# Will this change to a Trainium2 kernel pass its check?

The kernel runs 3 model parts in a row (gptneo, difft, gpt2xl) on the 8 cores of one Trainium2 chip. It is written with Tile and Bass and kept as a source tree under src/, which a build step joins into one file. The check builds it, runs it in the instruction-level simulator with the race detector on, and compares the outputs with a reference. The source before the change passes.

## The change

~~~diff
--- a/src/common/stream.py
+++ b/src/common/stream.py
@@ -1,5 +1,4 @@
 from concourse import mybir
-from src.common.ctx import LAST
 RING = 16
 DEPTH = 8
 ROW = 1024
@@ -42,7 +41,7 @@
         self.k, self.lists, self.ring, self.weights = k, {}, Ring(k.tc), {}
     def add(self, name, *sources, turned=False):
         self.lists[name] = sources, turned
-    def issue(self, name, gated=False):
+    def issue(self, name, fast=False, after=None):
         nc, a = self.k.nc, self.k.arena
         tiles, at, each = [], 0, None
         sources, turned = self.lists.pop(name)
@@ -58,7 +57,7 @@
                 else:
                     transfers += [(nc.sync, *t) for t in cut(tile, src, p, kt, at, col)]
                 col += wide
-            self.ring.send([tile], transfers, turned or gated, LAST["pe"] if gated else None)
+            self.ring.send([tile], transfers, turned or fast, after)
             tiles.append(tile)
             at += kt
         self.weights[name] = Weight(tiles, each)
--- a/src/gpt2xl/cache.py
+++ b/src/gpt2xl/cache.py
@@ -1,24 +1,18 @@
-from src.common.ctx import LAST
 from src.common.world import BF16
 from src.gpt2xl.config import DH, HEADS, PAIRS, SEQS
 from src.gpt2xl.plan import P
 HALF = SEQS // 2
-HEADS_EACH = 8
-def slices(k, t, src, at):
-    for h in range(0, src.shape[1], HEADS_EACH):
-        end = min(h + HEADS_EACH, src.shape[1])
-        yield k.nc.sync, t[:, at + h : at + end, :], src[:, h:end, :]
-def load_keys(k, ring, gated=False):
+def load_keys(k, ring, after):
     for half in range(2):
         src = k.ins[P + "k_past"][half * HALF : (half + 1) * HALF].rearrange("b h s e -> s (b h) e")
         t = k.arena.new(f"x_k{half}")
-        ring.send([t], list(slices(k, t, src, 0)), gated, LAST["pe"] if gated else None)
-def load_values(k, ring, gated=False):
+        ring.send([t], [(k.nc.sync, t[:], src)], True, after)
+def load_values(k, ring, after):
     t, transfers = k.arena.new("x_v"), []
     for b in range(0, SEQS, HALF):
         src = k.ins[P + "v_past"][b : b + HALF].rearrange("b h s e -> s (b h) e")
-        transfers += slices(k, t, src, b * HEADS)
-    ring.send([t], transfers, gated, LAST["pe"] if gated else None)
+        transfers.append((k.nc.sync, t[:, b * HEADS : (b + HALF) * HEADS, :], src))
+    ring.send([t], transfers, True, after)
 def heads_of(j, b):
     at = b * HEADS + 2 * j
     return slice(at, at + (2 if j < PAIRS - 1 else 1))
--- a/src/order.py
+++ b/src/order.py
@@ -3,13 +3,13 @@
 d.load
 gA.stat gA.norm
 gA.qkv*2 gA.attn*1 gB.stat*1 gA.qkv*1 gA.attn*1 gA.qkv*1 gB.stat*2 gA.qkv*2 gA.attn*1 gB.stat
-+g_wo +g_wup
++g_wo +x_k +g_wup
 vec.turn gA.attn*1 gB.norm*5 gA.attn*1 gB.norm*5 gA.attn gB.norm
 g.own d.const
 gA.wo
 """
 REST = """
-+x_k
++x_v
 gB.qkv*2 gB.attn*1 gB.qkv*1 gA.mid*2
 gB.attn*1 gB.qkv*1 gA.mid gB.qkv x.cache*3
 gB.attn*2 gA.up*2
@@ -17,28 +17,28 @@
 gB.attn*1 gA.up*2 gB.attn*1 gA.up*2 gB.attn*1 gA.up*2 gB.attn
 gB.wo
 gA.up*6 x.cache*3 gB.mid*1
-gA.up gB.mid*1 gA.down*1 gB.mid gA.down*2
-+x_v
-gA.down
+gA.up gB.mid*1 gA.down*1 gB.mid gA.down
 x.cache
 gB.up*4 gA.fin*2
 +d_wqkv +d_wo
 gB.up*2 gA.fin gB.up*6 dA.qkv*1 gB.up*2 dA.qkv gB.up
-+d_wgu
++d_wgu +d_wdown
 dA.attn*1 gB.down*1 gA.rows*1 dA.attn*1 gB.down*1 gA.rows dA.attn*1 gB.down*1 dA.attn gB.down*1 dA.wo gB.down
 gC.down*2 dA.mid*1
 gC.down*1 dA.mid gC.down
-+d_wdown +x_wqkv
 gB.fin*2 gB.fin dA.up*2 gC.fin*2 dA.up gC.fin dA.down
-dB.qkv*2 dA.fin dB.attn*1 dB.qkv dA.rows dB.attn*1 dC.qkv*1 dB.attn*1 dC.qkv gB.rows
-+x_wo +x_wup x.bias
+dB.qkv*1
++x_wqkv +x_wo
+dB.qkv*1 dA.fin dB.attn*1 dB.qkv dA.rows dB.attn*1 dC.qkv*1 dB.attn*1 dC.qkv gB.rows
+x.bias
 dC.attn*1 dB.attn*1 gC.rows x.qkv*1 dC.attn*1 dB.attn dC.attn*1
 dB.wo x.qkv dC.attn
 dC.wo
-+x_wdown
 x.attn*2 dB.mid*1 x.attn*1 dB.mid x.attn*2 dC.mid*1 x.attn*1
 dC.mid x.attn
-x.wo dB.up
+x.wo dB.up*1
++x_wup +x_wdown
+dB.up
 dC.up
 dB.down*3 x.up*1 dB.down x.up
 dC.down
@@ -47,5 +47,6 @@
 x.fin
 """
 TEXTS = (START, REST)
-GATED = {"g_wdown", "x_v", "d_wqkv", "d_wo"}
+GATED = {"g_wdown", "d_wqkv", "d_wo", "d_wgu", "d_wdown", "x_wqkv", "x_wo", "x_wup", "x_wdown"}
+FAST = GATED | {"g_wo"}
 
--- a/src/stages.py
+++ b/src/stages.py
@@ -1,4 +1,5 @@
-from src.order import GATED
+from src.common.ctx import LAST
+from src.order import FAST, GATED
 from src.difft import attention as d_attention
 from src.difft import enter as d_enter
 from src.difft import finish as d_finish
@@ -83,7 +84,8 @@
         return x_mlp.down(k)
     if what == "fin":
         return x_mlp.finish(k)
-def load(k, stream, tile, gated):
+def load(k, stream, tile):
+    after = LAST["pe"] if tile in GATED else None
     if tile == "g_x01":
         return g_norm.load(k, stream.ring, range(2))
     if tile == "g_x234":
@@ -93,14 +95,14 @@
     if tile == "g_xown":
         return g_norm.load_own(k)
     if tile == "x_k":
-        return x_cache.load_keys(k, stream.ring, gated)
+        return x_cache.load_keys(k, stream.ring, after)
     if tile == "x_v":
-        return x_cache.load_values(k, stream.ring, gated)
-    return stream.issue(tile, gated)
+        return x_cache.load_values(k, stream.ring, after)
+    return stream.issue(tile, tile in FAST, after)
 def make(k, stream):
     def stage(name):
         if name[0] == "+":
-            return once(lambda: load(k, stream, name[1:], name[1:] in GATED))
+            return once(lambda: load(k, stream, name[1:]))
         head, what = name.split(".")
         if head == "vec":
             return once(lambda: (k.vec.turn(0), k.vec.turn(1)))
~~~

## Review

The change moves weight and cache loads in src/order.py, splits gating into FAST and GATED, and sends each half of x_k and of x_v in one transfer. What do Ring.send, cut and Stream.issue in src/common/stream.py do with a tile, a fast flag and an after instruction?

~~~text
$ cat -n src/common/stream.py | sed -n '1,80p'
1	from concourse import mybir
2	from src.common.ctx import LAST
3	RING = 16
4	DEPTH = 8
5	ROW = 1024
6	class Weight:
7	    def __init__(self, tiles, each):
8	        self.tiles, self.each = tiles, each
9	    def __call__(self, kt):
10	        return self.tiles[kt // self.each][:, kt % self.each, :]
11	def rows(name, shape, dtype, dies, pieces=1):
12	    p, kt, c = shape
13	    each = -(-kt // pieces)
14	    return {f"{name}.{i}": ([p, min(each, kt - i * each), c], dtype, f"+{name}", dies) for i in range(pieces)}
15	class Ring:
16	    def __init__(self, tc):
17	        self.tc, self.turn, self.slot = tc, 0, 0
18	        self.fast = [tc.alloc_semaphore(f"fast{i}") for i in range(RING)]
19	        self.paced = [tc.alloc_semaphore(f"paced{i}") for i in range(DEPTH)]
20	    def send(self, tiles, transfers, fast=False, after=None):
21	        sems, first = self.paced, self.slot
22	        if fast:
23	            sems, first = [self.fast[self.turn % RING]], 0
24	            self.turn += 1
25	        else:
26	            self.slot += len(transfers)
27	        done = {}
28	        with self.tc.tile_critical(done=done) as section:
29	            count = dict.fromkeys(range(len(sems)), 0)
30	            for i, (engine, out, src) in enumerate(transfers):
31	                s = (first + i) % len(sems)
32	                if count[s] and not fast:
33	                    engine.wait_ge(sems[s], count[s])
34	                engine.dma_start(out=out, in_=src).then_inc(sems[s], 16)
35	                count[s] += 16
36	            done |= {(sems[s], n): tiles for s, n in count.items() if n}
37	        if after is not None:
38	            wait = mybir.DependencyInfo(mybir.DependencyClass.Sync, mybir.DependencyReason.DATA)
39	            self.tc.add_manual_dep(section, after.ins.name, wait, reason="the exchanges before it have the DMA engines to themselves")
40	class Stream:
41	    def __init__(self, k):
42	        self.k, self.lists, self.ring, self.weights = k, {}, Ring(k.tc), {}
43	    def add(self, name, *sources, turned=False):
44	        self.lists[name] = sources, turned
45	    def issue(self, name, gated=False):
46	        nc, a = self.k.nc, self.k.arena
47	        tiles, at, each = [], 0, None
48	        sources, turned = self.lists.pop(name)
49	        while f"{name}.{len(tiles)}" in a.table:
50	            piece = f"{name}.{len(tiles)}"
51	            tile, (p, kt, _) = a.new(piece), a.table[piece][0]
52	            each = each or kt
53	            transfers, col = [], 0
54	            for src in sources:
55	                wide = src.shape[1]
56	                if turned:
57	                    transfers.append((nc.sync, tile[:, :, col : col + wide], src.rearrange("(p k) c -> p k c", p=p)[:, at : at + kt, :]))
58	                else:
59	                    transfers += [(nc.sync, *t) for t in cut(tile, src, p, kt, at, col)]
60	                col += wide
61	            self.ring.send([tile], transfers, turned or gated, LAST["pe"] if gated else None)
62	            tiles.append(tile)
63	            at += kt
64	        self.weights[name] = Weight(tiles, each)
65	def cut(tile, src, p, kt, at, col):
66	    wide, left = src.shape[1], src.shape[0] - at * p
67	    most = ROW // 2
68	    step = max(1, most // wide)
69	    full = min(kt, left // p)
70	    for i in range(0, full, step):
71	        n = min(step, full - i)
72	        rows = src[(at + i) * p : (at + i + n) * p, :].rearrange("(k p) c -> p k c", p=p)
73	        for c in range(0, wide, most):
74	            end = min(c + most, wide)
75	            yield tile[:, i : i + n, col + c : col + end], rows[:, :, c:end]
76	    if full < kt:
77	        rest = left - full * p
78	        for c in range(0, wide, most):
79	            end = min(c + most, wide)
80	            yield tile[:rest, full, col + c : col + end], src[(at + full) * p :, c:end]
~~~

Ring.send puts fast transfers on one of 16 semaphores by turn and slow ones on 8 paced semaphores with in-section waits. One hazard is arena sharing at the moved loads. The arena in which Stream.issue takes each tile is held in k.arena, whose table gives a shape per tile. Which files are in src, so that the arena can be found?

~~~text
$ wc -l src/*
    1 src/NAME
  206 src/build.py
   86 src/common/arena.py
    1 src/common/bass_.py
   60 src/common/colnorm.py
   23 src/common/consts.py
   25 src/common/ctx.py
   19 src/common/exchange.py
   23 src/common/order.py
   36 src/common/partial.py
    9 src/common/pipeline.py
   37 src/common/rownorm.py
   19 src/common/rows.py
   17 src/common/rsqrt.py
   10 src/common/softmax.py
   28 src/common/spread.py
   80 src/common/stream.py
   14 src/common/total.py
   27 src/common/vectors.py
   35 src/common/world.py
   48 src/difft/attention.py
    8 src/difft/config.py
   31 src/difft/enter.py
   15 src/difft/finish.py
   23 src/difft/mlp.py
   54 src/difft/plan.py
   17 src/difft/proj.py
   41 src/difft/qkv.py
   77 src/gpt2xl/attention.py
   44 src/gpt2xl/cache.py
    8 src/gpt2xl/config.py
   42 src/gpt2xl/enter.py
   61 src/gpt2xl/mlp.py
   18 src/gpt2xl/norm.py
   58 src/gpt2xl/plan.py
   33 src/gptneo/attention.py
   11 src/gptneo/config.py
   16 src/gptneo/finish.py
   24 src/gptneo/mlp.py
   52 src/gptneo/norm.py
   51 src/gptneo/plan.py
   17 src/gptneo/proj.py
   17 src/gptneo/qkv.py
    8 src/main.py
   50 src/order.py
   45 src/schedule.py
  115 src/stages.py
 1740 total
~~~

src has an arena in src/common/arena.py. How does the arena place tiles and decide which lifetimes may share bytes?

~~~text
$ cat -n src/common/arena.py | sed -n '1,80p'
1	import bisect
2	import math
3	import random
4	from concourse import mybir
5	from src.common.world import F32
6	ALIGN = 32
7	BANK = 2048
8	CAPACITY = 212_800
9	def size_of(shape, dtype, bufs):
10	    per = math.prod(shape[1:]) * mybir.dt.size(dtype)
11	    return (per + ALIGN - 1) // ALIGN * ALIGN * bufs
12	def place(rows, names):
13	    placed, out = [], {}
14	    for name in names:
15	        size, born, dies = rows[name]
16	        at = 0
17	        for off, end, b, d in placed:
18	            if b <= dies and born <= d:
19	                if off - at >= size:
20	                    break
21	                at = max(at, end)
22	        bisect.insort(placed, (at, at + size, born, dies))
23	        out[name] = at
24	    return out, max((p[1] for p in placed), default=0)
25	def pack(rows, limit=0, seeds=8, tries=1500):
26	    best = None
27	    for seed in range(1, seeds + 1):
28	        rng = random.Random(seed)
29	        names = sorted(rows, key=lambda n: ((rows[n][1] - rows[n][2]) * rng.uniform(0.7, 1.3), n))
30	        now = place(rows, names)
31	        for i in range(tries):
32	            best = now if best is None or now[1] < best[1] else best
33	            if best[1] <= limit:
34	                return best
35	            name = rng.choice([n for n in names if now[0][n] + rows[n][0] >= now[1] - BANK])
36	            at = names.index(name)
37	            trial = names[:at] + names[at + 1 :]
38	            trial.insert(rng.randrange(at + 1), name)
39	            then = place(rows, trial)
40	            if then[1] <= now[1] + 3000 * (1 - i / tries) * rng.random():
41	                names, now = trial, then
42	    return best
43	def spans(order):
44	    first, last = {"start": -1, "end": len(order)}, {"start": -1, "end": len(order)}
45	    for i, (stage, _) in enumerate(order):
46	        first.setdefault(stage, i)
47	        last[stage] = i
48	    return first, last
49	def rows_of(order, tables):
50	    first, last = spans(order)
51	    table, rows = {}, {}
52	    for part in tables:
53	        for name, (shape, dtype, born, dies, *rest) in part.items():
54	            assert name not in table, name
55	            bufs = rest[0] if rest else 1
56	            table[name] = (shape, dtype, bufs)
57	            end = max(last[d] for d in (dies if isinstance(dies, tuple) else (dies,)))
58	            rows[name] = (size_of(shape, dtype, bufs), first[born], end)
59	            assert first[born] <= end, name
60	    return table, rows
61	class Arena:
62	    def __init__(self, tc, order, tables, banks):
63	        self.tc, self.banks, self.last = tc, banks, {}
64	        self.table, rows = rows_of(order, tables)
65	        self.offsets, self.high = pack(rows, CAPACITY)
66	        assert self.high <= CAPACITY, f"arena: {self.high} bytes of {CAPACITY}"
67	    def open(self, stack):
68	        self.sb = stack.enter_context(self.tc.tile_pool(name="arena", bufs=1))
69	        self.ps = stack.enter_context(self.tc.psum_pool(name="banks", bufs=1))
70	    def new(self, name):
71	        shape, dtype, bufs = self.table[name]
72	        tile = self.sb.tile(list(shape), dtype, name=name, tag=name, bufs=bufs, offset=self.offsets[name])
73	        self.last[name] = tile
74	        return tile
75	    def get(self, name):
76	        return self.last[name] if name in self.last else self.new(name)
77	    def bank(self, group, shape, dtype):
78	        first, count, each = self.banks[group]
79	        flat = self.ps.tile([128, each * BANK // 4], F32, name=f"ps_{group}", tag=group, bufs=count, offset=first * BANK)
80	        if dtype != F32:
~~~

The arena packs tiles by stage-index lifetimes, born at the first entry of the born stage and ending at the last entry of the last dying stage, and asserts 212800 bytes; loads moved earlier lengthen lifetimes, which opens an out of memory hazard. Which sizes and lifetimes does the gpt2xl plan give to the x_ tiles?

~~~text
$ cat -n src/gpt2xl/plan.py | sed -n '1,58p'
1	from src.common import stream as st
2	from src.common.world import BF16, F32, cut
3	from src.gpt2xl.config import COLS, DH, GROUPS, HEADS, HIDDEN, KT, MT, PAD, PAIRS, PAST, SEQS, TOKENS, WIDTH
4	P = "gpt2xl_"
5	SPEC = (
6	    {P + n: cut(2, 1) for n in ("w_q", "w_k", "w_v", "w_o", "w_up")}
7	    | {P + n: cut(1, 0) for n in ("b_q", "b_k", "b_v", "b_up")}
8	    | {P + n: cut(4, 0) for n in ("k_past", "v_past")}
9	    | {P + "w_down": cut(2, 0)}
10	)
11	TILES = {
12	    "x_bqkv": ([TOKENS, 3 * COLS], F32, "x.bias", "x.qkv"),
13	    "x_bo": ([TOKENS, WIDTH], BF16, "x.bias", "x.attn"),
14	    "x_bdown": ([TOKENS, WIDTH], BF16, "x.bias", "x.up"),
15	    "x_half": ([128, 2], F32, "x.bias", "x.attn"),
16	    "x_k0": ([PAST, SEQS * HEADS // 2, DH], BF16, "+x_k", "x.cache"),
17	    "x_k1": ([PAST, SEQS * HEADS // 2, DH], BF16, "+x_k", "x.cache"),
18	    "x_kT": ([128, GROUPS, PAST], BF16, "x.cache", "x.attn"),
19	    "x_v": ([PAST, SEQS * HEADS, DH], BF16, "+x_v", "x.attn"),
20	    "x_in": ([64, WIDTH], BF16, "dA.rows", "x.attn"),
21	    "x_res": ([TOKENS, WIDTH], F32, "x.attn", "x.fin"),
22	    "x_xn": ([TOKENS, PAD], BF16, "x.qkv", "x.up"),
23	    "x_h": ([128, KT, TOKENS], BF16, "x.qkv", "x.up"),
24	    "x_ht": ([128, KT, TOKENS], F32, "x.qkv", "x.up"),
25	    "x_qkv": ([TOKENS, 3 * COLS], BF16, "x.qkv", "x.qkv"),
26	    "x_mine": ([SEQS, 3 * WIDTH + 64], BF16, "x.qkv", "x.attn"),
27	    "x_qkvT": ([128, 3, PAIRS, SEQS], BF16, "x.attn", "x.attn"),
28	    "x_q2": ([128, GROUPS, 2], BF16, "x.attn", "x.attn"),
29	    "x_qk": ([128, GROUPS], F32, "x.attn", "x.attn"),
30	    "x_sT": ([128, 2, GROUPS], F32, "x.attn", "x.attn"),
31	    "x_s": ([GROUPS, 2, PAST + 1], F32, "x.attn", "x.attn"),
32	    "x_e": ([GROUPS, 2, PAST + 1], F32, "x.attn", "x.attn"),
33	    "x_p": ([GROUPS, 2, PAST + 1], BF16, "x.attn", "x.attn"),
34	    "x_stat": ([GROUPS, 3, 2], F32, "x.attn", "x.attn"),
35	    "x_pT": ([PAST, 2, GROUPS], BF16, "x.attn", "x.attn"),
36	    "x_new": ([GROUPS, 2, DH], BF16, "x.attn", "x.attn"),
37	    "x_newv": ([128, GROUPS], F32, "x.attn", "x.attn"),
38	    "x_mixT": ([128, GROUPS], BF16, "x.attn", "x.attn"),
39	    "x_mixall": ([128, 8, GROUPS], BF16, "x.attn", "x.wo"),
40	    "x_mix": ([128, KT, TOKENS], BF16, "x.wo", "x.wo"),
41	    "x_y": ([TOKENS, COLS], BF16, "x.wo", "x.wo"),
42	    "x_yall": ([TOKENS, WIDTH], BF16, "x.wo", "x.up"),
43	    "x_hid": ([128, MT, TOKENS], BF16, "x.up", "x.down"),
44	    "x_part": ([128, KT * TOKENS], BF16, "x.down", "x.down"),
45	    "x_parts": ([128, 8, KT * TOKENS], BF16, "x.down", "x.fin"),
46	    "x_sum": ([128, KT, TOKENS], F32, "x.fin", "x.fin"),
47	    "x_out": ([TOKENS, WIDTH], BF16, "x.fin", "x.fin"),
48	}
49	TILES |= st.rows("x_wqkv", [128, KT, 3 * COLS], BF16, "x.qkv", 2)
50	TILES |= st.rows("x_wo", [128, KT, COLS], BF16, "x.wo")
51	TILES |= st.rows("x_wup", [128, KT, HIDDEN], BF16, "x.up", 2)
52	TILES |= st.rows("x_wdown", [128, MT, WIDTH], BF16, "x.down")
53	VECTORS = ("g_a", "b_a", "g_m", "b_m", "b_up")
54	def loads(stream, ins):
55	    g = lambda n: ins[P + n]
56	    stream.add("x_wqkv", g("w_q"), g("w_k"), g("w_v"))
57	    for n in ("w_o", "w_up", "w_down"):
58	        stream.add("x_" + n.replace("_", ""), g(n))
~~~

The arena's limit of 212800 bytes per partition also covers the gptneo tiles that live beside the early x_k and x_v loads. Which sizes and lifetimes does the gptneo plan give to the g tiles?

~~~text
$ cat -n src/gptneo/plan.py | sed -n '1,51p'
1	from src.common import partial, spread, stream as st
2	from src.common.world import BF16, F32, cut
3	from src.gptneo.config import CHUNKS, DH, HEADS, HIDDEN, KT, MT, NORM_PIECES, PARTS, PIECES, WIDTH
4	P = "gptneo_"
5	SPEC = {P + n: cut(2, 1) for n in ("w_q", "w_k", "w_v", "w_up")} | {P + n: cut(2, 0) for n in ("w_o", "w_down")} | {P + "b_up": cut(1, 0)}
6	VECTORS = ("b_o", "g_m", "b_m", "b_down", "b_up")
7	COLS = HEADS * DH
8	TILES = {
9	    "g_mean": ([128, 128], F32, "start", "gB.mid"),
10	    "g_xown": ([80, WIDTH], BF16, "+g_xown", "g.own"),
11	    "g_gb": ([128, 2, KT], BF16, "+g_gb", "+g_gb"),
12	    "g_gbf": ([128, 2, KT], F32, "+g_gb", "gB.norm"),
13	    "g_hT": ([128, KT, 640], BF16, "gA.norm", "gB.qkv"),
14	    "g_qT": ([128, HEADS, 640], BF16, "gA.qkv", "gB.attn"),
15	    "g_kT": ([128, HEADS, 640], BF16, "gA.qkv", "gB.attn"),
16	    "g_v": ([128, 5, COLS], BF16, "gA.qkv", "gB.attn"),
17	    "g_p": ([128, 384], BF16, "gA.attn", "gB.attn", 3),
18	    "g_pT": ([128, 384], BF16, "gA.attn", "gB.attn", 3),
19	    "g_stat": ([128, 3], F32, "gA.attn", "gB.attn", 4),
20	}
21	for n in ("g_wq", "g_wk", "g_wv"):
22	    TILES |= st.rows(n, [128, KT, COLS], BF16, "gB.qkv", 2)
23	TILES |= st.rows("g_wo", [128, HEADS, WIDTH], BF16, "gB.wo")
24	TILES |= st.rows("g_wup", [128, KT, HIDDEN], BF16, "gB.up", 4)
25	TILES |= st.rows("g_wdown", [128, MT, WIDTH], BF16, ("gB.down", "gC.down"), 4)
26	for j in range(5):
27	    s = "AB"[j >= 2]
28	    TILES[f"g_x{j}"] = ([128, WIDTH], BF16, "+g_x01" if j < 2 else "+g_x234", f"g{s}.stat")
29	    TILES[f"g_xn{j}"] = ([128, WIDTH], BF16, f"g{s}.stat", f"g{s}.norm")
30	for s, c in CHUNKS.items():
31	    n = c.name
32	    TILES |= {
33	        f"{n}_res": ([128, c.own, KT], F32, "g.own", "gA.fin" if s == "A" else ("gB.fin", "gC.fin")),
34	        f"{n}_mixT": ([128, HEADS, 8, c.blocks, 16], BF16, f"{n}.attn", f"{n}.wo"),
35	        f"{n}_x1": ([128, c.own, KT], F32, f"{n}.mid", f"{n}.mid"),
36	        f"{n}_hid": ([128, MT, 8, c.own], BF16, f"{n}.up", "gA.down" if s == "A" else ("gB.down", "gC.down")),
37	    }
38	    TILES |= partial.rows(f"{n}1", c, KT, PIECES, f"{n}.wo", f"{n}.mid")
39	    TILES |= spread.rows(n, c, KT, NORM_PIECES, f"{n}.mid", f"{n}.up")
40	for s, (c, _) in PARTS.items():
41	    n = c.name
42	    TILES |= {
43	        f"{n}_y": ([128, c.own, KT], BF16, f"{n}.fin", (f"d{s}.mid", f"{n}.rows")),
44	        f"{n}_rows": ([c.own, WIDTH], BF16, f"{n}.rows", f"{n}.rows"),
45	    }
46	    TILES |= partial.rows(f"{n}2", c, KT, PIECES, f"{n}.down", f"{n}.fin")
47	def loads(stream, ins):
48	    for n in ("w_q", "w_k", "w_v"):
49	        stream.add("g_" + n.replace("_", ""), ins[P + n], turned=True)
50	    for n in ("w_o", "w_up", "w_down"):
51	        stream.add("g_" + n.replace("_", ""), ins[P + n])
~~~

The peak of the packed arena also depends on the difft weights, of which d_wdown is now loaded earlier. Which sizes and lifetimes does the difft plan give to the d tiles?

~~~text
$ cat -n src/difft/plan.py | sed -n '1,54p'
1	from src.common import partial, spread, stream as st
2	from src.common.world import BF16, F32, cut
3	from src.difft.config import CHUNKS, DQ, DV, HIDDEN, KT, MT, PAIR, PIECES, WIDEST, WIDTH
4	P = "difft_"
5	SPEC = {P + n: cut(2, 1) for n in ("w_q", "w_k", "w_v", "w_mgate", "w_mup")} | {P + n: cut(2, 0) for n in ("w_o", "w_mdown")}
6	VECTORS = ("g_a", "g_m")
7	def every(stage):
8	    return tuple(f"d{s}.{stage}" for s in CHUNKS)
9	TILES = {
10	    "d_mean": ([128, 128], F32, "d.load", every("mid")),
11	    "d_gh": ([128, DV], F32, "d.const", every("attn")),
12	    "d_ghb": ([128, DV], BF16, "d.load", "d.const"),
13	    "d_lam": ([128, 4, DQ], BF16, "d.load", "d.const"),
14	    "d_lamx": ([128, 2, DQ], F32, "d.const", "d.const"),
15	    "d_cut": ([128, 4], F32, "d.const", every("attn")),
16	    "d_cos": ([128, 4, 48], BF16, "d.load", every("qkv")),
17	    "d_sin": ([128, 4, 48], BF16, "d.load", every("qkv")),
18	    "d_h": ([128, KT, 128], BF16, "dA.qkv", every("qkv")),
19	    "d_rope": ([128, 2, 384], F32, "dA.qkv", every("qkv")),
20	    "d_qk": ([128, 2 * PAIR, DQ], BF16, "dA.qkv", every("qkv"), 2),
21	    "d_qT": ([DQ, PAIR, 512], BF16, "dA.qkv", every("attn")),
22	    "d_kT": ([DQ, PAIR, 512], BF16, "dA.qkv", every("attn")),
23	    "d_v": ([128, 4, DV], BF16, "dA.qkv", every("attn")),
24	    "d_e": ([128, PAIR, 512], BF16, "dA.attn", every("attn"), 2),
25	    "d_p": ([128, 512], BF16, "dA.attn", every("attn"), 2),
26	    "d_pT": ([128, 512], BF16, "dA.attn", every("attn"), 2),
27	    "d_stat": ([128, PAIR, 3], F32, "dA.attn", every("attn"), 3),
28	    "d_ms": ([128, 2], F32, "dA.attn", every("attn"), 3),
29	    "d_mix": ([128, 2, DV], BF16, "dA.attn", every("attn"), 2),
30	    "d_silu": ([128, 2, WIDEST], F32, "dA.up", every("up"), 2),
31	}
32	TILES |= st.rows("d_wqkv", [128, KT, 576], BF16, every("qkv"), 2)
33	TILES |= st.rows("d_wo", [DQ, PAIR, WIDTH], BF16, every("wo"))
34	TILES |= st.rows("d_wgu", [128, KT, 2 * HIDDEN], BF16, every("up"), 2)
35	TILES |= st.rows("d_wdown", [128, MT, WIDTH], BF16, every("down"))
36	for s, c in CHUNKS.items():
37	    n = c.name
38	    TILES |= {
39	        f"{n}_mixT": ([DQ, PAIR, 8, c.blocks, 16], BF16, f"{n}.attn", f"{n}.wo"),
40	        f"{n}_x1": ([128, c.own, KT], F32, f"{n}.mid", f"{n}.fin"),
41	        f"{n}_hid": ([128, MT, c.tokens], BF16, f"{n}.up", f"{n}.down"),
42	        f"{n}_y": ([128, c.own, KT], BF16, f"{n}.fin", f"{n}.rows"),
43	        f"{n}_rows": ([c.own, WIDTH], BF16, f"{n}.rows", f"{n}.rows"),
44	    }
45	    TILES |= spread.rows(f"{n}1", c, KT, PIECES[s], f"g{s}.fin", f"{n}.qkv")
46	    TILES |= partial.rows(f"{n}1", c, KT, PIECES[s], f"{n}.wo", f"{n}.mid")
47	    TILES |= spread.rows(f"{n}2", c, KT, PIECES[s], f"{n}.mid", f"{n}.up")
48	    TILES |= partial.rows(f"{n}2", c, KT, PIECES[s], f"{n}.down", f"{n}.fin")
49	def loads(stream, ins):
50	    g = lambda n: ins[P + n]
51	    stream.add("d_wqkv", g("w_q"), g("w_k"), g("w_v"))
52	    stream.add("d_wo", g("w_o"))
53	    stream.add("d_wgu", g("w_mgate"), g("w_mup"))
54	    stream.add("d_wdown", g("w_mdown"))
~~~

The three plans give shapes by symbolic constants and lifetimes by stage, with g_wup dying at gB.up and x_k at x.cache. Which numbers do WIDTH, KT, MT, HIDDEN, COLS, HEADS and the piece counts have in gptneo?

~~~text
$ grep -rnE '^[A-Z].* = ' src
src/gptneo/config.py:2:WIDTH, KT = 2048, 16
src/gptneo/config.py:3:HEADS, DH = 2, 128
src/gptneo/config.py:4:HIDDEN, MT = 1024, 8
src/gptneo/config.py:5:EPS, SCALE = 1e-05, 0.0884
src/gptneo/config.py:6:A, B = Chunk("gA", 0, 2), Chunk("gB", 2, 3)
src/gptneo/config.py:7:CHUNKS = {"A": A, "B": B}
src/gptneo/config.py:8:PARTS = {"A": A.part("gA", 0, 2), "B": B.part("gB", 2, 2), "C": B.part("gC", 4, 1)}
src/gptneo/config.py:9:PIECES = 2
src/gptneo/config.py:10:NORM_PIECES = 2
src/gptneo/config.py:11:WHOLE = {"A": "gA", "B": "gB", "C": "gB"}
src/gptneo/mlp.py:6:AHEAD = 2
src/gptneo/plan.py:4:P = "gptneo_"
src/gptneo/plan.py:5:SPEC = {P + n: cut(2, 1) for n in ("w_q", "w_k", "w_v", "w_up")} | {P + n: cut(2, 0) for n in ("w_o", "w_down")} | {P + "b_up": cut(1, 0)}
src/gptneo/plan.py:6:VECTORS = ("b_o", "g_m", "b_m", "b_down", "b_up")
src/gptneo/plan.py:7:COLS = HEADS * DH
src/gptneo/plan.py:8:TILES = {
src/schedule.py:15:BANKS = {"mm": (0, 3, 1), "at": (3, 3, 1), "tp": (6, 2, 1)}
src/schedule.py:16:ORDERED = ({ENGINES.PE, ENGINES.Activation, ENGINES.DVE, ENGINES.SP, ENGINES.Pool}, {ENGINES.PE, ENGINES.Pool})
src/common/world.py:3:BF16, F32 = mybir.dt.bfloat16, mybir.dt.float32
src/common/world.py:4:ENGINES = mybir.EngineType
src/common/world.py:5:ACT, ALU, AX = mybir.ActivationFunctionType, mybir.AluOpType, mybir.AxisListType
src/common/world.py:6:CORES = 8
src/common/world.py:7:GROUPS = [list(range(CORES))]
src/common/world.py:8:EACH = ("core_a", "core_b", "hbm")
src/common/world.py:9:BLOCK = 128
src/common/world.py:10:OWN = BLOCK // CORES
src/common/ctx.py:2:LAST = {}
src/common/arena.py:6:ALIGN = 32
src/common/arena.py:7:BANK = 2048
src/common/arena.py:8:CAPACITY = 212_800
src/common/colnorm.py:3:WIDEST = 16 * 48
src/common/colnorm.py:4:TILES = {
src/common/stream.py:3:RING = 16
src/common/stream.py:4:DEPTH = 8
src/common/stream.py:5:ROW = 1024
src/common/consts.py:2:NEG = -1.0e30
src/common/consts.py:3:TILES = {
src/common/vectors.py:2:ROWS = 2
src/common/vectors.py:3:TILES = {f"vec_rows{i}": ([128, 128], BF16, "start", "vec.turn") for i in range(ROWS)} | {f"vec_cols{i}": ([128, 128], F32, "start", "end") for i in range(ROWS)}
src/common/exchange.py:3:GATHER = dict(repeat="R p f -> S p R f")
(80 lines in all)
~~~

Whether the arena runs out of memory stays open. Which HEADS, PAST, SEQS, GROUPS, KT and HIDDEN does src/gpt2xl/config.py set?

~~~text
$ cat -n src/gpt2xl/config.py | sed -n '1,8p'
1	WIDTH, KT, PAD = 1600, 13, 13 * 128
2	TOKENS, SEQS, HEADS, DH, PAST = 48, 6, 25, 64, 128
3	COLS, HIDDEN, MT = 200, 800, 7
4	PAIRS = 13
5	GROUPS = PAIRS * SEQS
6	EPS, SCALE = 1e-05, 0.125
7	def rows_of(kt, width=WIDTH):
8	    return min(128, width - kt * 128)
~~~

With 150 rows of 64 BF16 values, x_v takes 19200 bytes and x_k0 plus x_k1 together 19200, x_kT 78*128*2=19968. The new order makes d_wdown live with g_wdown, so the peak there decides. Which KT, HIDDEN, MT, PAIR and WIDTH does src/difft/config.py set?

~~~text
$ cat -n src/difft/config.py | sed -n '1,8p'
1	from src.common.world import Chunk
2	WIDTH, KT = 1536, 12
3	PAIR, DQ, DV = 2, 96, 192
4	HIDDEN, MT = 512, 4
5	EPS, SCALE, HEAD_GAIN, CUT = 1e-05, 0.102062073, 0.4, 0.6
6	CHUNKS = {"A": Chunk("dA", 0, 1), "B": Chunk("dB", 1, 2), "C": Chunk("dC", 3, 1)}
7	PIECES = {"A": 1, "B": 1, "C": 1}
8	WIDEST = max(c.tokens for c in CHUNKS.values())
~~~

d weights come to 13824+6144+24576+12288=56832 bytes, x_v 19200, x_kT 19968, g_wdown 8*2048*2=32768, all live at gB.down in the new order; peaks also depend on the shared tables. Which tiles and lifetimes do the files in src/common declare for norms, partials, spreads, vectors and constants?

~~~text
$ grep -rnE '\(\[|def rows|TILES|return \{' src/common
src/common/partial.py:4:def rows(name, chunk, tiles, pieces, made, used):
src/common/partial.py:8:        out[f"{name}_sent{i}"] = ([128, 8, each], BF16, made, used)
src/common/partial.py:9:        out[f"{name}_got{i}"] = ([128, 8, each], BF16, made, used)
src/common/arena.py:35:            name = rng.choice([n for n in names if now[0][n] + rows[n][0] >= now[1] - BANK])
src/common/arena.py:49:def rows_of(order, tables):
src/common/arena.py:79:        flat = self.ps.tile([128, each * BANK // 4], F32, name=f"ps_{group}", tag=group, bufs=count, offset=first * BANK)
src/common/colnorm.py:4:TILES = {
src/common/colnorm.py:5:    "cn_sq": ([128, WIDEST], F32, "start", "end"),
src/common/colnorm.py:6:    "cn_c": ([128, WIDEST], F32, "start", "end"),
src/common/colnorm.py:7:    "cn_st": ([128, 2, 2, 48], F32, "start", "end", 2),
src/common/colnorm.py:8:    "cn_a": ([128, 48], F32, "start", "end", 2),
src/common/colnorm.py:9:    "cn_m2": ([128, 48], F32, "start", "end", 2),
src/common/colnorm.py:10:    "cn_rstd": ([128, 48], F32, "start", "end", 2),
src/common/spread.py:4:def rows(name, chunk, tiles, pieces, made, used):
src/common/spread.py:8:        out[f"{name}_h{i}"] = ([128, per, chunk.own], BF16, made, used)
src/common/spread.py:9:        out[f"{name}_all{i}"] = ([128, 8, per, chunk.own], BF16, made, used)
src/common/stream.py:11:def rows(name, shape, dtype, dies, pieces=1):
src/common/stream.py:14:    return {f"{name}.{i}": ([p, min(each, kt - i * each), c], dtype, f"+{name}", dies) for i in range(pieces)}
src/common/stream.py:61:            self.ring.send([tile], transfers, turned or gated, LAST["pe"] if gated else None)
src/common/consts.py:3:TILES = {
src/common/consts.py:4:    "ident": ([128, 128], BF16, "start", "end"),
src/common/consts.py:5:    "ident32": ([128, 128], F32, "x.bias", "end"),
src/common/consts.py:6:    "mask_causal": ([128, 128], BF16, "start", "dC.attn"),
src/common/consts.py:7:    "mask_far": ([128, 128], BF16, "start", "gB.attn"),
src/common/vectors.py:3:TILES = {f"vec_rows{i}": ([128, 128], BF16, "start", "vec.turn") for i in range(ROWS)} | {f"vec_cols{i}": ([128, 128], F32, "start", "end") for i in range(ROWS)}
src/common/exchange.py:8:def rows_of_blocks(blocks):
src/common/rsqrt.py:5:TILES = {f"rs_{n}": ([128, 48], F32, "start", "end", 2) for n in "tyz"}
src/common/rownorm.py:3:TILES = {
src/common/rownorm.py:4:    "rn_stats": ([128, 4, 6], F32, "start", "end", 3),
src/common/rownorm.py:5:    "rn_mv": ([128, 2], F32, "start", "end", 3),
src/common/rownorm.py:6:    "rn_mean": ([128, 4], F32, "start", "end", 3),
src/common/rownorm.py:7:    "rn_var": ([128, 4], F32, "start", "end", 3),
src/common/rownorm.py:8:    "rn_rstd": ([128, 4], F32, "start", "end", 3),
~~~

The grep listed the shared tables; at the last dA.mid, between two gC.down entries, the new order has g_wdown 32768, d weights 56832, x_v 19200 and x_kT 19968 live together with partials and spreads. The spread tiles of dA2 are born at dA.mid, which adds to the same moment. How large exactly are the tiles that src/common/partial.py declares?

~~~text
$ cat -n src/common/partial.py | sed -n '1,36p'
1	from src.common.ctx import chain
2	from src.common.exchange import SCATTER, opened
3	from src.common.world import BF16, F32
4	def rows(name, chunk, tiles, pieces, made, used):
5	    each = chunk.own * tiles // pieces
6	    out = {}
7	    for i in range(pieces):
8	        out[f"{name}_sent{i}"] = ([128, 8, each], BF16, made, used)
9	        out[f"{name}_got{i}"] = ([128, 8, each], BF16, made, used)
10	    return out
11	def shaped(ps, act):
12	    return ps if act.ndim == 2 else ps.rearrange("p (r o) -> p r o", r=act.shape[1])
13	def run(k, chunk, w, acts, tiles, name, pieces, on="a"):
14	    nc, a = k.nc, k.arena
15	    n = chunk.tokens
16	    per = tiles // pieces
17	    each = max(e for e in range(1, per + 1) if per % e == 0 and e * n <= 512)
18	    turns = 0
19	    for piece in range(pieces):
20	        sent = a.new(f"{name}_sent{piece}")
21	        out = sent[:].rearrange("p s (m o) -> p s m o", m=per)
22	        def unit(m0):
23	            nonlocal turns
24	            ps = a.bank("mm", [128, each, n], F32)
25	            for g in range(each):
26	                m = piece * per + m0 + g
27	                chain(nc, shaped(ps[:, g, :], acts[0]), [(w(kk)[:, m * 128 : (m + 1) * 128], x) for kk, x in enumerate(acts)])
28	            k.evac(out[:, :, m0 : m0 + each, :], ps.rearrange("p g (s o) -> p s g o", s=8), on=on[turns % len(on)])
29	            turns += 1
30	        for m0 in range(0, per - each, each):
31	            unit(m0)
32	            yield
33	        with opened(k, [a.new(f"{name}_got{piece}")[:]], (chunk.name, piece)) as send:
34	            unit(per - each)
35	            send(0, sent[:], SCATTER)
36	        yield
~~~

Each partial takes 2*8*own*KT*2 bytes: 16384 for own 32, 8192 for own 16 in gptneo, 6144 for dA. World.py gives own 16 per block and spread.py adds 3456 bytes for dA2, so the sum of live sizes at the last dA.mid is 12192+67584+92512+39168=211456, below 212800 by 1344; packing stays open. Moved loads may now lie over other tiles' bytes, and in a part-filled last k tile cut writes only the first rest rows. Do the gpt2xl readers of x_wqkv, x_wo, x_wup and x_wdown stay inside the written rows?

~~~text
$ grep -rnE 'rows_of\(|k\.w\[|PAD|memset' src/gpt2xl
src/gpt2xl/norm.py:3:from src.gpt2xl.config import EPS, KT, PAD, TOKENS, WIDTH
src/gpt2xl/norm.py:7:    nc.gpsimd.memset(xn[:, WIDTH:], 0.0)
src/gpt2xl/config.py:1:WIDTH, KT, PAD = 1600, 13, 13 * 128
src/gpt2xl/config.py:7:def rows_of(kt, width=WIDTH):
src/gpt2xl/mlp.py:8:    m, w, y = a.new("x_mix"), k.w["x_wo"], a.new("x_y")
src/gpt2xl/mlp.py:13:        chain(nc, ps[:], [(m[: rows_of(kt), kt, :], w(kt)[: rows_of(kt), :]) for kt in range(KT)])
src/gpt2xl/mlp.py:18:    res, w, hid, b = a.get("x_res"), k.w["x_wup"], a.new("x_hid"), k.vec["gpt2xl_b_up"]
src/gpt2xl/mlp.py:23:        n = rows_of(m, HIDDEN)
src/gpt2xl/mlp.py:25:        chain(nc, ps[:], [(w(kt)[: rows_of(kt), m * 128 : m * 128 + n], h[: rows_of(kt), kt, :]) for kt in range(KT)])
src/gpt2xl/mlp.py:31:    hid, w, part = a.get("x_hid"), k.w["x_wdown"], a.new("x_part")
src/gpt2xl/mlp.py:32:    nc.gpsimd.memset(part[64:, (KT - 1) * TOKENS :], 0.0)
src/gpt2xl/mlp.py:34:        n = rows_of(lo)
src/gpt2xl/mlp.py:38:            chain(nc, ps[:, at], [(w(kk)[: rows_of(kk, HIDDEN), m * 128 : m * 128 + n], hid[: rows_of(kk, HIDDEN), kk, :]) for kk in range(MT)])
src/gpt2xl/mlp.py:55:            n = rows_of(m)
src/gpt2xl/plan.py:3:from src.gpt2xl.config import COLS, DH, GROUPS, HEADS, HIDDEN, KT, MT, PAD, PAIRS, PAST, SEQS, TOKENS, WIDTH
src/gpt2xl/plan.py:22:    "x_xn": ([TOKENS, PAD], BF16, "x.qkv", "x.up"),
src/gpt2xl/enter.py:12:    nc.gpsimd.memset(half[:], 0.0)
src/gpt2xl/enter.py:13:    nc.gpsimd.memset(half[:64, 0:1], SCALE)
src/gpt2xl/enter.py:14:    nc.gpsimd.memset(half[64:, 1:2], SCALE)
src/gpt2xl/enter.py:31:    w, out = k.w["x_wqkv"], a.new("x_qkv")
src/gpt2xl/enter.py:33:    nc.gpsimd.memset(mine[:, 3 * WIDTH :], 0.0)
src/gpt2xl/enter.py:36:        chain(nc, ps[:], [(h[: rows_of(kt), kt, :], w(kt)[: rows_of(kt), lo : lo + 300]) for kt in range(KT)])
src/gpt2xl/attention.py:20:    nc.gpsimd.memset(q2[:], 0.0)
src/gpt2xl/attention.py:69:    nc.gpsimd.memset(out[64:, full:], 0.0)
~~~

Readers use rows_of, so unwritten weight rows of the last k tile stay unread. Packing within 212800 bytes stays open, as its result was not computed. Does the changed kernel pass the check?

## Verdict

1. The change moves loads in src/order.py, makes x_k and more weights fast (x_v was so already), takes the LAST["pe"] gate off x_v and puts it on more weights. The order of compute stages stays.
2. Semaphores: stream.py lines 20 to 39 give a fast section one of 16 semaphores.
3. Shared bytes: lifetimes follow the new order (arena.py 43 to 60). In a part-filled last k tile cut writes only the first rest rows (stream.py 76 to 80); rows_of keeps reads inside written rows (mlp.py 13, 25, 38).
4. Heaviest risk, memory: at the last dA.mid, d_wdown lives beside g_wdown. Common 12192, g tiles 67584, d tiles 92512, x_v and x_kT 39168 sum to 211456, below 212800 by 1344. At gB.mid beside gA.down the sum is 205760.
5. Whether pack, with 8 seeds and 1500 tries, reaches the limit was not computed and stays open. It likely does, as many pieces are small.
6. Outcome: likely passes.

Forecast: passes.

## The check

~~~text
tile_stack_gptneo_difft_gpt2xl.py: 45 modules, 1576 lines
Relative error of output 0 in the simulator: 4.206e-03
Relative error of output 1 in the simulator: 5.975e-03
Relative error of output 2 in the simulator: 7.247e-03
1 passed
~~~

## What the pass rests on

The changed kernel passed, so pack placed the arena within 212800 bytes although the computed sum at the last dA.mid was 211456. The order of loads against the death of g_wdown at gC.down carries this margin. Does the arena's assertion fail when x_wqkv, 13*600*2=15600 bytes, is loaded before that death?

The order in src/order.py loads x_wqkv only after gC.down, where src/gptneo/plan.py line 25 ends g_wdown. The tiles live at the last dA.mid sum to 211456 bytes (12192 common, 67584 g, 92512 d, 39168 x). Loading x_wqkv beside d_wdown adds at least 15600 bytes, its two pieces before rounding, and makes at least 227056 bytes live together, above CAPACITY 212800. No placement can fit that, so the assertion at src/common/arena.py line 66 should stop the build as out of memory.

~~~diff
--- a/src/order.py
+++ b/src/order.py
@@ -22,13 +22,13 @@
 gB.up*4 gA.fin*2
 +d_wqkv +d_wo
 gB.up*2 gA.fin gB.up*6 dA.qkv*1 gB.up*2 dA.qkv gB.up
-+d_wgu +d_wdown
++d_wgu +d_wdown +x_wqkv
 dA.attn*1 gB.down*1 gA.rows*1 dA.attn*1 gB.down*1 gA.rows dA.attn*1 gB.down*1 dA.attn gB.down*1 dA.wo gB.down
 gC.down*2 dA.mid*1
 gC.down*1 dA.mid gC.down
 gB.fin*2 gB.fin dA.up*2 gC.fin*2 dA.up gC.fin dA.down
 dB.qkv*1
-+x_wqkv +x_wo
++x_wo
 dB.qkv*1 dA.fin dB.attn*1 dB.qkv dA.rows dB.attn*1 dC.qkv*1 dB.attn*1 dC.qkv gB.rows
 x.bias
 dC.attn*1 dB.attn*1 gC.rows x.qkv*1 dC.attn*1 dB.attn dC.attn*1
~~~

Out of memory: the build should stop in the Arena constructor with an assertion that names at least 227056 bytes of 212800, before the simulator runs.

~~~text
tile_stack_gptneo_difft_gpt2xl.py: 45 modules, 1576 lines
src/main.py:8: in tile_stack_gptneo_difft_gpt2xl_kernel
src/schedule.py:31: in schedule__run
src/common/arena.py:66: in __init__
E   AssertionError: arena: 227072 bytes of 212800
1 failed
~~~

## Why

The changed src/order.py loads d_wdown while g_wdown still lives, but x_wqkv only after the last gC.down, where src/gptneo/plan.py ends g_wdown. The tiles live at the last dA.mid sum to 211456 bytes, below CAPACITY 212800 in src/common/arena.py, and the passing run shows that pack placed them. Moving only the x_wqkv load, to beside that of d_wdown, stopped the build at arena.py line 66 with 227072 bytes: its two pieces, rounded up to multiples of 32, add 8416+7200=15616 to 211456. The runs do not isolate the FAST and GATED sets, the other moved loads, or the larger transfers of x_k and x_v. Here the orders that loaded x_wqkv after the last gC.down fitted the arena, and the one that loaded it before, beside d_wdown, did not.

Read before the verdict: src/common/stream.py:1-80, src/common/arena.py:1-80, src/gpt2xl/plan.py:1-58, src/gptneo/plan.py:1-51, src/difft/plan.py:1-54, src/gpt2xl/config.py:1-8, src/difft/config.py:1-8, src/common/partial.py:1-36.
